# Will this change to a Trainium2 kernel pass its check?

The kernel runs 4 model parts in a row (deberta, fastc, griffin, zamba) on the 8 cores of one Trainium2 chip. It is written with Tile and Bass and kept as a source tree under src/, which a build step joins into one file. The check builds it, runs it in the instruction-level simulator with the race detector on, and compares the outputs with a reference. The source before the change passes.

## The change

~~~diff
--- a/src/common/clock.py
+++ b/src/common/clock.py
@@ -1,4 +1,5 @@
 def keep(g, bank, count):
     for _ in range(count):
-        g.nc.tensor.matmul(g.arena.bank(bank), lhsT=g.c.ones[:, 0:128], rhs=g.c.ones[:], start=True, stop=True)
+        last = g.nc.tensor.matmul(g.arena.bank(bank), lhsT=g.c.ones[:, 0:128], rhs=g.c.ones[:], start=True, stop=True)
+    return last
 
--- a/src/griffin/recur.py
+++ b/src/griffin/recur.py
@@ -10,7 +10,8 @@
     r, arena = g.griffin, g.arena
     made = g.sem.pe[0]
     bent, raised, rooted = g.sem.act[:3]
-    capped, squared, opened, fed, run_, mixed = g.sem.dve[:6]
+    squared, opened, fed, run_, mixed = g.sem.dve[:5]
+    capped, mixed_first = g.sem.pool[:2]
     done = {
         (made, 6): [r.us0[:], r.us1[:], r.w_gate[:], r.w_gate_tail[:], r.flat[:], g.c.ones[:], *arena.held(7)],
         (bent, 6): [r.half[:], *arena.held(0, 2, 4, 5)],
@@ -21,7 +22,8 @@
         (opened, 4): [r.u_own[:], r.tail_u[:]],
         (fed, 4): [],
         (run_, 4): [r.keep[:], r.feed[:]],
-        (mixed, 4): [r.gate[:], r.side_own[:], r.tail_side[:], r.mix[:], r.tail_mix[:]],
+        (mixed_first, 2): [r.gate[:], r.side_own[:], r.tail_side[:], r.mix[:], r.tail_mix[:]],
+        (mixed, 2): [r.gate[:], r.side_own[:], r.tail_side[:], r.mix[:], r.tail_mix[:]],
     }
     with g.tc.tile_critical(name="gr_recur", done=done):
         clock.keep(g, 7, 12)
@@ -29,8 +31,8 @@
             gates(g, piece, made)
         for h in range(2):
             bend(g, h, made, bent, raised)
-            shrink(g, h, bent, raised, capped, squared, opened)
-            trail(g, h, squared, opened, rooted, fed, run_, mixed)
+            shrink(g, h, bent, raised, capped, mixed_first, squared, opened)
+            trail(g, h, capped, squared, opened, rooted, fed, run_, (mixed_first, mixed))
 def gates(g, piece, made):
     pe, r, chunks = g.nc.tensor, g.griffin, PIECES[piece]
     us = (r.us0, r.us1)[piece]
@@ -62,19 +64,23 @@
     act.activation(r.keep[BLOCK, 0, HALVES[h]], r.keep[BLOCK, 0, HALVES[h]], ACT.Exp, scale=r.decay[BLOCK, 0:1], bias=r.decay[BLOCK, 0:1]).then_inc(raised, 1)
     act.wait_ge(bent, 3 * h + 3)
     act.activation(r.keep[TAIL_AT, 1, HALVES[h]], r.th[0:TAIL, HALVES[h]], ACT.Exp, scale=r.decay[0:TAIL, 2:3], bias=r.decay[0:TAIL, 2:3]).then_inc(raised, 1)
-def shrink(g, h, bent, raised, capped, squared, opened):
-    dve, r = g.nc.vector, g.griffin
+def shrink(g, h, bent, raised, capped, mixed_first, squared, opened):
+    dve, pool, r = g.nc.vector, g.nc.gpsimd, g.griffin
     inputs = ((r.gate[BLOCK, 0, HALVES[h]], flat(r.u_own)[BLOCK, HALVES[h]]), (r.th[TAIL_AT, HALVES[h]], flat(r.tail_u)[TAIL_AT, HALVES[h]]))
     for i, lanes in enumerate(LANES):
         keep = r.keep[lanes, i, HALVES[h]]
-        dve.wait_ge(raised, 2 * h + i + 1)
-        dve.tensor_scalar(keep, keep, 1.0, None, ALU.min).then_inc(capped, 1)
+        pool.wait_ge(raised, 2 * h + i + 1)
+        if n := 2 * h + i:
+            pool.wait_ge(capped, n)
+        if n == 2:
+            pool.wait_ge(mixed_first, 2)
+        pool.tensor_scalar(keep, keep, 1.0, None, ALU.min).then_inc(capped, 1)
         gate, u = inputs[i]
         dve.wait_ge(bent, 3 * h + 2 + i)
         dve.scalar_tensor_tensor(r.gate[lanes, i, HALVES[h]], gate, 1.0, u, ALU.add, ALU.mult).then_inc(opened, 1)
         dve.wait_ge(capped, 2 * h + i + 1)
         dve.tensor_tensor(r.feed[lanes, i, HALVES[h]], keep, keep, ALU.mult).then_inc(squared, 1)
-def trail(g, h, squared, opened, rooted, fed, run_, mixed):
+def trail(g, h, capped, squared, opened, rooted, fed, run_, mixed):
     act, dve, r = g.nc.scalar, g.nc.vector, g.griffin
     for i, lanes in enumerate(LANES):
         feed = r.feed[lanes, i, HALVES[h]]
@@ -91,7 +97,10 @@
         if h:
             dve.wait_ge(run_, i + 1)
         dve.tensor_tensor_scan(gate, keep, feed, first, ALU.mult, ALU.add).then_inc(run_, 1)
-        dve.wait_ge(run_, n + 1)
+        engine = dve if h else g.nc.gpsimd
+        engine.wait_ge(run_, n + 1)
+        if h == 0:
+            engine.wait_ge(*((mixed[0], 1) if i else (capped, 2)))
         side, mix = ((r.side_own, r.mix), (r.tail_side, r.tail_mix))[i]
-        dve.tensor_tensor(mix[lanes, HALVES[h]], gate, flat(side)[lanes, HALVES[h]], ALU.mult).then_inc(mixed, 1)
+        engine.tensor_tensor(mix[lanes, HALVES[h]], gate, flat(side)[lanes, HALVES[h]], ALU.mult).then_inc(mixed[h], 1)
 
--- a/src/zamba/close.py
+++ b/src/zamba/close.py
@@ -1,5 +1,5 @@
 from concourse import bass, mybir
-from src.common import stream
+from src.common import clock, stream
 from src.zamba.config import COLS, D, EPS, HEADS, T, V
 from src.zamba.enter import root_of
 from src.zamba.plan import W_O
@@ -50,8 +50,9 @@
     summed, closed = g.sem.pe[0], g.sem.dve[0]
     outs, y = ((z.outs0, z.y0), (z.outs1, z.y1))[q]
     total = g.arena.bank(2 * q)[:, 0:COLS]
-    done = {(summed, 1): [outs[:], g.c.eye[:]], (closed, 1): [y[:], z.x[:], z.root2[:], *g.arena.held(2 * q)]}
+    done = {(summed, 1): [outs[:], g.c.eye[:], g.c.ones[:], *g.arena.held(2 * q)], (closed, 1): [y[:], z.x[:], z.root2[:], *g.arena.held(2 * q)]}
     with g.tc.tile_critical(name=f"za_finish{q}", done=done):
+        clock.keep(g, 2 * q + 1, 8)
         for c in range(8):
             last = nc.tensor.matmul(total, lhsT=g.c.eye[:], rhs=outs[:, c, :], start=c == 0, stop=c == 7)
         last.then_inc(summed, 1)
--- a/src/zamba/mix.py
+++ b/src/zamba/mix.py
@@ -1,16 +1,18 @@
 from concourse import mybir
+from src.common import clock
 from src.zamba.config import HEADS, T
 from src.zamba.plan import G_O
 ACT, ALU = mybir.ActivationFunctionType, mybir.AluOpType
 def run(g):
     z, arena = g.zamba, g.arena
-    mixed = g.sem.pe[0]
+    mixed, warmed = g.sem.pe[:2]
     squared, gained = g.sem.act[:2]
     weighed, skipped = g.sem.dve[:2]
     gated = g.sem.pool[0]
     done = {
         (weighed, HEADS): [z.fade[:], z.link[:]],
         (mixed, HEADS): [z.v[:], z.w[:]],
+        (warmed, 1): [g.c.ones[:], *arena.held(4)],
         (skipped, HEADS): [z.u[:], z.skip[:], *arena.held(6, 7)],
         (gated, HEADS): [z.gate[:]],
         (squared, HEADS): [z.sq2[:]],
@@ -24,8 +26,10 @@
             if s < HEADS:
                 weigh(g, s, mixed, weighed)
                 mix(g, s, weighed, skipped, mixed)
+                last = clock.keep(g, 4, 2)
             if s:
                 finish(g, s - 1, mixed, skipped, gated, squared, gained)
+        last.then_inc(warmed, 1)
 def weigh(g, h, mixed, weighed):
     dve, z = g.nc.vector, g.zamba
     if h >= 2:
~~~

## Review

The diff changes recur.py, clock.py, close.py and mix.py. What waits and increments does the original recur.py hold on each engine in gates, bend and shrink?

~~~text
$ cat -n src/griffin/recur.py | sed -n '1,80p'
1	from concourse import mybir
2	from src.common import clock, stream
3	from src.griffin.config import CHUNKS, HALVES, MAIN, MINE, PIECES, SIDE_BY_SIDE, TAIL, TAIL_AT
4	from src.griffin.plan import W_U
5	ACT, ALU = mybir.ActivationFunctionType, mybir.AluOpType
6	BLOCK = slice(0, MAIN)
7	LANES = (BLOCK, TAIL_AT)
8	flat = lambda t: t[:].rearrange("p r t -> p (r t)")
9	def run(g):
10	    r, arena = g.griffin, g.arena
11	    made = g.sem.pe[0]
12	    bent, raised, rooted = g.sem.act[:3]
13	    capped, squared, opened, fed, run_, mixed = g.sem.dve[:6]
14	    done = {
15	        (made, 6): [r.us0[:], r.us1[:], r.w_gate[:], r.w_gate_tail[:], r.flat[:], g.c.ones[:], *arena.held(7)],
16	        (bent, 6): [r.half[:], *arena.held(0, 2, 4, 5)],
17	        (raised, 4): [r.th[:], r.decay[:]],
18	        (rooted, 4): [],
19	        (capped, 4): [],
20	        (squared, 4): [],
21	        (opened, 4): [r.u_own[:], r.tail_u[:]],
22	        (fed, 4): [],
23	        (run_, 4): [r.keep[:], r.feed[:]],
24	        (mixed, 4): [r.gate[:], r.side_own[:], r.tail_side[:], r.mix[:], r.tail_mix[:]],
25	    }
26	    with g.tc.tile_critical(name="gr_recur", done=done):
27	        clock.keep(g, 7, 12)
28	        for piece in range(2):
29	            gates(g, piece, made)
30	        for h in range(2):
31	            bend(g, h, made, bent, raised)
32	            shrink(g, h, bent, raised, capped, squared, opened)
33	            trail(g, h, squared, opened, rooted, fed, run_, mixed)
34	def gates(g, piece, made):
35	    pe, r, chunks = g.nc.tensor, g.griffin, PIECES[piece]
36	    us = (r.us0, r.us1)[piece]
37	    for h in range(2):
38	        for i in range(3):
39	            out = g.arena.bank(3 * h + i)[0 : MAIN if i < 2 else SIDE_BY_SIDE, 0 : 3 * MINE]
40	            for k in chunks:
41	                weights = r.w_gate[:, i, k, :] if i < 2 else r.w_gate_tail[:, k, :]
42	                at = (k - chunks[0]) * MINE
43	                last = pe.matmul(out, lhsT=weights, rhs=us[:, 3 * h : 3 * h + 3, at : at + MINE], start=k == 0, stop=i < 2 and k == CHUNKS - 1)
44	                if piece == h == 0 and i == 0:
45	                    stream.free(g, W_U + k, last)
46	                if piece == h == 0 and i == 1 and k == 0:
47	                    stream.arrived(g, last)
48	            if piece and i == 2:
49	                last = pe.matmul(out, lhsT=r.flat[:, 0:SIDE_BY_SIDE], rhs=g.c.ones[:, 0 : 3 * MINE], start=False, stop=True)
50	            if piece:
51	                last.then_inc(made, 1)
52	def bend(g, h, made, bent, raised):
53	    act, r = g.nc.scalar, g.griffin
54	    n = HALVES[h].stop - HALVES[h].start
55	    bank = lambda i: g.arena.bank(3 * h + i)[:, 0:n]
56	    for i, (out, src, bias) in enumerate(((r.keep[BLOCK, 0, HALVES[h]], bank(0)[BLOCK], r.half[BLOCK, 0:1]), (r.gate[BLOCK, 0, HALVES[h]], bank(1)[BLOCK], r.half[BLOCK, 1:2]))):
57	        act.wait_ge(made, 3 * h + i + 1)
58	        act.activation(out, src, ACT.Tanh, scale=0.5, bias=bias).then_inc(bent, 1)
59	    act.wait_ge(made, 3 * h + 3)
60	    act.activation(r.th[:, HALVES[h]], bank(2)[0:SIDE_BY_SIDE], ACT.Tanh, scale=0.5).then_inc(bent, 1)
61	    act.wait_ge(bent, 3 * h + 1)
62	    act.activation(r.keep[BLOCK, 0, HALVES[h]], r.keep[BLOCK, 0, HALVES[h]], ACT.Exp, scale=r.decay[BLOCK, 0:1], bias=r.decay[BLOCK, 0:1]).then_inc(raised, 1)
63	    act.wait_ge(bent, 3 * h + 3)
64	    act.activation(r.keep[TAIL_AT, 1, HALVES[h]], r.th[0:TAIL, HALVES[h]], ACT.Exp, scale=r.decay[0:TAIL, 2:3], bias=r.decay[0:TAIL, 2:3]).then_inc(raised, 1)
65	def shrink(g, h, bent, raised, capped, squared, opened):
66	    dve, r = g.nc.vector, g.griffin
67	    inputs = ((r.gate[BLOCK, 0, HALVES[h]], flat(r.u_own)[BLOCK, HALVES[h]]), (r.th[TAIL_AT, HALVES[h]], flat(r.tail_u)[TAIL_AT, HALVES[h]]))
68	    for i, lanes in enumerate(LANES):
69	        keep = r.keep[lanes, i, HALVES[h]]
70	        dve.wait_ge(raised, 2 * h + i + 1)
71	        dve.tensor_scalar(keep, keep, 1.0, None, ALU.min).then_inc(capped, 1)
72	        gate, u = inputs[i]
73	        dve.wait_ge(bent, 3 * h + 2 + i)
74	        dve.scalar_tensor_tensor(r.gate[lanes, i, HALVES[h]], gate, 1.0, u, ALU.add, ALU.mult).then_inc(opened, 1)
75	        dve.wait_ge(capped, 2 * h + i + 1)
76	        dve.tensor_tensor(r.feed[lanes, i, HALVES[h]], keep, keep, ALU.mult).then_inc(squared, 1)
77	def trail(g, h, squared, opened, rooted, fed, run_, mixed):
78	    act, dve, r = g.nc.scalar, g.nc.vector, g.griffin
79	    for i, lanes in enumerate(LANES):
80	        feed = r.feed[lanes, i, HALVES[h]]
~~~

The diff also adds clock.keep to mix.py of zamba. What does its loop order on each engine, and which banks and semaphores does it name?

~~~text
$ cat -n src/zamba/mix.py | sed -n '1,53p'
1	from concourse import mybir
2	from src.zamba.config import HEADS, T
3	from src.zamba.plan import G_O
4	ACT, ALU = mybir.ActivationFunctionType, mybir.AluOpType
5	def run(g):
6	    z, arena = g.zamba, g.arena
7	    mixed = g.sem.pe[0]
8	    squared, gained = g.sem.act[:2]
9	    weighed, skipped = g.sem.dve[:2]
10	    gated = g.sem.pool[0]
11	    done = {
12	        (weighed, HEADS): [z.fade[:], z.link[:]],
13	        (mixed, HEADS): [z.v[:], z.w[:]],
14	        (skipped, HEADS): [z.u[:], z.skip[:], *arena.held(6, 7)],
15	        (gated, HEADS): [z.gate[:]],
16	        (squared, HEADS): [z.sq2[:]],
17	        (gained, 1): [z.mg0[:]],
18	        (gained, 2): [z.mg1[:]],
19	        (gained, 3): [z.mg2[:]],
20	        (gained, HEADS): [z.mg3[:], z.m[:], z.cols[:]],
21	    }
22	    with g.tc.tile_critical(name="za_mix", done=done):
23	        for s in range(HEADS + 1):
24	            if s < HEADS:
25	                weigh(g, s, mixed, weighed)
26	                mix(g, s, weighed, skipped, mixed)
27	            if s:
28	                finish(g, s - 1, mixed, skipped, gated, squared, gained)
29	def weigh(g, h, mixed, weighed):
30	    dve, z = g.nc.vector, g.zamba
31	    if h >= 2:
32	        dve.wait_ge(mixed, h - 1)
33	    dve.tensor_tensor(z.w[:, h % 2, :], z.fade[:, h, :], z.link[:], ALU.mult).then_inc(weighed, 1)
34	def mix(g, h, weighed, skipped, mixed):
35	    pe, z = g.nc.tensor, g.zamba
36	    bank = g.arena.bank(6 + h % 2)[:, 0:T]
37	    pe.wait_ge(weighed, h + 1)
38	    if h >= 2:
39	        pe.wait_ge(skipped, h - 1)
40	    pe.matmul(bank, lhsT=z.v[:, h, 0, :], rhs=z.w[:, h % 2, 0:T], start=True, stop=False)
41	    pe.matmul(bank[:, 128:], lhsT=z.v[:, h, 1, :], rhs=z.w[:, h % 2, T:], start=False, stop=True).then_inc(mixed, 1)
42	def finish(g, h, mixed, skipped, gated, squared, gained):
43	    nc, z, m = g.nc, g.zamba, g.zamba.m[:, h % 2, :]
44	    nc.vector.wait_ge(mixed, h + 1)
45	    if h >= 2:
46	        nc.vector.wait_ge(squared, h - 1)
47	    nc.vector.scalar_tensor_tensor(m, z.u[:, h, :], z.skip[:, h : h + 1], g.arena.bank(6 + h % 2)[:, 0:T], ALU.mult, ALU.add).then_inc(skipped, 1)
48	    nc.gpsimd.wait_ge(skipped, h + 1)
49	    nc.gpsimd.tensor_tensor(m, m, z.gate[:, h, :], ALU.mult).then_inc(gated, 1)
50	    nc.scalar.wait_ge(gated, h + 1)
51	    out = (z.mg0, z.mg1, z.mg2, z.mg3)[h]
52	    nc.scalar.activation(out[:], m, ACT.Copy, scale=z.cols[:, G_O + h : G_O + h + 1]).then_inc(gained, 1)
53	    nc.scalar.activation(z.sq2[:, h, :], m, ACT.Square).then_inc(squared, 1)
~~~

close.py of zamba is changed too. Which banks does it use in finish and in the steps before, and what orders them?

~~~text
$ cat -n src/zamba/close.py | sed -n '1,59p'
1	from concourse import bass, mybir
2	from src.common import stream
3	from src.zamba.config import COLS, D, EPS, HEADS, T, V
4	from src.zamba.enter import root_of
5	from src.zamba.plan import W_O
6	ALU = mybir.AluOpType
7	def residual(g):
8	    y2 = g.y_all[2][0:T, :, :].rearrange("(q p) r d -> p q (r d)", p=128)
9	    g.nc.sync.dma_start(out=g.zamba.x[:], in_=y2[:, :, bass.ds(g.c.pid % 4 * COLS, COLS)])
10	def squares(g):
11	    nc, z, bank = g.nc, g.zamba, g.arena.bank(4)[:, 0:2]
12	    summed, filed = g.sem.pe[0], g.sem.dve[0]
13	    done = {(summed, 1): [z.sq2[:], g.c.ones[:]], (filed, 1): [z.sums2[:], *g.arena.held(4)]}
14	    with g.tc.tile_critical(name="za_squares2", done=done):
15	        for q in range(2):
16	            for h in range(HEADS):
17	                last = nc.tensor.matmul(bank[:, q : q + 1], lhsT=z.sq2[:, h, q * 128 : (q + 1) * 128], rhs=g.c.ones[:, 0:1], start=h == 0, stop=h == HEADS - 1)
18	        last.then_inc(summed, 1)
19	        nc.vector.wait_ge(summed, 1)
20	        nc.vector.tensor_copy(z.sums2[:], bank).then_inc(filed, 1)
21	def project(g, q):
22	    nc, z = g.nc, g.zamba
23	    summed, moved, kept = g.sem.pe[0], g.sem.act[0], g.sem.dve[0]
24	    out, banks = ((z.out0, (0, 1, 2, 3)), (z.out1, (5, 6, 7, 4)))[q]
25	    w, mg = [stream.slot(g, W_O + i) for i in range(2)], (z.mg0, z.mg1, z.mg2, z.mg3)
26	    done = {
27	        (summed, 4): [*(t[:] for t in mg), *(s[:] for s in w)],
28	        (moved, 2): [out[:], *g.arena.held(banks[0], banks[2])],
29	        (kept, 2): [out[:], *g.arena.held(banks[1], banks[3])],
30	    }
31	    with g.tc.tile_critical(name=f"za_out{q}", done=done):
32	        for h in range(HEADS):
33	            for n in range(4):
34	                at = h % 2 * D + n * 512
35	                last = nc.tensor.matmul(g.arena.bank(banks[n]), lhsT=mg[h][:, q * 128 : (q + 1) * 128], rhs=w[h // 2][:, at : at + 512], start=h == 0, stop=h == HEADS - 1)
36	                if h == HEADS - 1:
37	                    last.then_inc(summed, 1)
38	        for n in range(4):
39	            engine, copy, sem = (nc.vector, nc.vector.tensor_copy, kept) if n % 2 else (nc.scalar, nc.scalar.copy, moved)
40	            engine.wait_ge(summed, n + 1)
41	            copy(out[:, 2 * n : 2 * n + 2, :], g.arena.bank(banks[n]).rearrange("p (s c) -> p s c", s=2)).then_inc(sem, 1)
42	def root(g):
43	    z = g.zamba
44	    added, rooted = g.sem.dve[0], g.sem.pool[0]
45	    done = {(added, 2): [z.all_sums2[:]], (rooted, 1): [z.root2[:], g.c.root[:]]}
46	    with g.tc.tile_critical(name="za_root2", done=done):
47	        root_of(g, z.all_sums2[:], z.root2[:], V, EPS, added, rooted)
48	def finish(g, q):
49	    nc, z = g.nc, g.zamba
50	    summed, closed = g.sem.pe[0], g.sem.dve[0]
51	    outs, y = ((z.outs0, z.y0), (z.outs1, z.y1))[q]
52	    total = g.arena.bank(2 * q)[:, 0:COLS]
53	    done = {(summed, 1): [outs[:], g.c.eye[:]], (closed, 1): [y[:], z.x[:], z.root2[:], *g.arena.held(2 * q)]}
54	    with g.tc.tile_critical(name=f"za_finish{q}", done=done):
55	        for c in range(8):
56	            last = nc.tensor.matmul(total, lhsT=g.c.eye[:], rhs=outs[:, c, :], start=c == 0, stop=c == 7)
57	        last.then_inc(summed, 1)
58	        nc.vector.wait_ge(summed, 1)
59	        nc.vector.scalar_tensor_tensor(y[:], total, z.root2[:, q : q + 1], z.x[:, q, :], ALU.mult, ALU.add).then_inc(closed, 1)
~~~

The sections name their banks through arena.bank and arena.held. How does the arena place banks and what does held return?

~~~text
$ cat -n src/common/arena.py | sed -n '1,46p'
1	from types import SimpleNamespace
2	from concourse import bass, mybir
3	BF16 = mybir.dt.bfloat16
4	F32 = mybir.dt.float32
5	SIZE = {BF16: 2, F32: 4}
6	P = 128
7	CONSTS = (16512, 16512 + 5632)
8	WEIGHTS = (CONSTS[1], CONSTS[1] + 9 * 12288)
9	WORK = (WEIGHTS[1], 229344)
10	class Arena:
11	    def __init__(self, nc):
12	        self.nc, self.at, self.placed = nc, {}, {}
13	        self.slab = nc.alloc_sbuf_tensor("slab", [P, (WORK[1] - CONSTS[0]) // 4], F32)
14	        self.pairs = [nc.alloc_psum_tensor(f"pair{i}", [P, 1024], F32) for i in range(2)]
15	        self.singles = [nc.alloc_psum_tensor(f"bank{i}", [P, 512], F32) for i in range(4, 8)]
16	    def place(self, region, name, shape, dtype=BF16):
17	        at = self.at.setdefault(region, region[0])
18	        self.at[region] = at + -(-nbytes(shape, dtype) // 32) * 32
19	        assert self.at[region] <= region[1], f"{name}: region ends at {region[1]}, needs {self.at[region]}"
20	        return self.put(name, shape, dtype, at)
21	    def put(self, name, shape, dtype, at):
22	        tensor = self.nc.alloc_sbuf_tensor_at(name, list(shape), dtype, offset=at)
23	        self.placed[tensor.name] = tensor
24	        return tensor
25	    def lay(self, layer, plan, region):
26	        out = SimpleNamespace()
27	        for name, (at, shape, dtype) in plan.items():
28	            assert at % 32 == 0 and region[0] + at + nbytes(shape, dtype) <= region[1], f"{layer} {name}: {at} + {nbytes(shape, dtype)}"
29	            setattr(out, name, self.put(f"{layer}_{name}", shape, dtype, region[0] + at))
30	        return out
31	    def bank(self, i, dtype=F32):
32	        ap = self.pairs[i // 2][:, i % 2 * 512 : i % 2 * 512 + 512] if i < 4 else self.singles[i - 4][:]
33	        return ap if dtype == F32 else ap.bitcast(dtype)
34	    def pair(self, i, width):
35	        return self.pairs[i][:].rearrange("p (b n) -> p b n", b=2)[:, :, 0:width]
36	    def whole(self, ap):
37	        return self.placed[ap.tensor.name][:]
38	    def held(self, *banks):
39	        return [self.pairs[b // 2][:] if b < 4 else self.singles[b - 4][:] for b in banks]
40	def nbytes(shape, dtype):
41	    size = SIZE[dtype]
42	    for n in shape[1:]:
43	        size *= n
44	    return size
45	def recut(view, steps):
46	    return bass.AP(view.tensor, view.offset, steps)
~~~

The lines of recur.py up to 80 show each engine's waits in gates, bend and shrink. What order does the rest of trail impose?

~~~text
$ cat -n src/griffin/recur.py | sed -n '77,96p'
77	def trail(g, h, squared, opened, rooted, fed, run_, mixed):
78	    act, dve, r = g.nc.scalar, g.nc.vector, g.griffin
79	    for i, lanes in enumerate(LANES):
80	        feed = r.feed[lanes, i, HALVES[h]]
81	        act.wait_ge(squared, 2 * h + i + 1)
82	        act.activation(feed, feed, ACT.Sqrt, scale=-1.0, bias=1.0).then_inc(rooted, 1)
83	    for i, lanes in enumerate(LANES):
84	        n = 2 * h + i
85	        keep, gate, feed = (t[lanes, i, HALVES[h]] for t in (r.keep, r.gate, r.feed))
86	        dve.wait_ge(rooted, n + 1)
87	        dve.wait_ge(opened, n + 1)
88	        dve.scalar_tensor_tensor(feed, feed, 0.5, gate, ALU.mult, ALU.mult).then_inc(fed, 1)
89	        dve.wait_ge(fed, n + 1)
90	        first = r.gate[lanes, i, HALVES[0].stop - 1 : HALVES[0].stop] if h else 0.0
91	        if h:
92	            dve.wait_ge(run_, i + 1)
93	        dve.tensor_tensor_scan(gate, keep, feed, first, ALU.mult, ALU.add).then_inc(run_, 1)
94	        dve.wait_ge(run_, n + 1)
95	        side, mix = ((r.side_own, r.mix), (r.tail_side, r.tail_mix))[i]
96	        dve.tensor_tensor(mix[lanes, HALVES[h]], gate, flat(side)[lanes, HALVES[h]], ALU.mult).then_inc(mixed, 1)
~~~

The sources pass a done mapping of (semaphore, count) to tiles into tile_critical. Which docs pages describe tile_critical and done?

~~~text
$ grep -rnE 'tile_critical|done=|\bdone\b' docs
(library or docs, not printed)
~~~

The docs grep pointed to 02-tile.md lines 118 to 160. Hazards: Pool joining gr_recur may block or cycle, split mixed counts, lost run_ wait, Pool arithmetic on keep and mix, banks 4, 1 and 3. What do entry and done impose on an added engine?

~~~text
$ cat -n docs/trainium-docs/programming-models/02-tile.md | sed -n '112,172p'
(library or docs, not printed)
~~~

With done given, Tile makes body instructions wait for earlier work on their tensors, counts semaphores from entry, makes a tile wait for all its keys and leaves order inside the body to the kernel. What values do HALVES, TAIL_AT, TAIL, MAIN and SIDE_BY_SIDE have in griffin/config.py?

~~~text
$ cat -n src/griffin/config.py | sed -n '1,17p'
1	T, D, F = 512, 1024, 3072
2	OWN, HALF = 64, 256
3	IN = D // 2
4	KI, KD, KF = IN // 128, D // 128, F // 8 // 128
5	CHUNKS, Q, CUT = 10, 16, 7
6	MAIN, TAIL = Q * CUT, Q * (CHUNKS - CUT)
7	TAIL_AT = slice(64, 64 + TAIL)
8	SIDE_BY_SIDE = 64 + TAIL
9	ROWS, HALO, MINE = 104, 4, 96
10	HALVES = (slice(0, 288), slice(288, 512))
11	GROUPS = (range(0, 4), range(8, 10), range(4, 8))
12	PIECES = (range(0, 4), range(4, 10))
13	TAPS = 4
14	EPS = 1e-6
15	def spec(every, pair):
16	    wide = {f"griffin_w_{n}": (None, every) for n in ("r", "i", "mgate", "mup")}
17	    return wide | {f"griffin_{n}": (every,) for n in ("b_r", "b_i", "rate")} | {"griffin_w_mdown": (every, None)}
~~~

config.py lines 6 to 10 give lanes 0:112 and 64:112 and halves 0:288 and 288:512, so the two halves of mix, gate and keep share no bytes. Which docs lines say how the race detector treats back-to-back instructions on GpSimd?

~~~text
$ grep -rnE 'race detector|semaphore race|[Ss]ame[- ]engine|may finish out of order|GpSimd.*(min|tensor_scalar).*(not|only|support)' docs/trainium-docs
(library or docs, not printed)
~~~

The docs grep pointed to 04-gpsimd-engine.md line 145 on unwaited Pool pairs; which pairs of Pool instructions must be ordered by a wait?

~~~text
$ cat -n docs/trainium-docs/engines/04-gpsimd-engine.md | sed -n '100,155p'
(library or docs, not printed)
~~~

For raw Bass, lines 133 to 145 ask for a wait on the producer's semaphore where a Pool instruction reads partitions that another Q7 core wrote in the Pool instruction just before; the new waits on capped and mixed_first chain all Pool operations of gr_recur one after another. Which zamba lines use bank 4 or list it under a key before za_mix?

~~~text
$ grep -rnE '\.bank\(|\.held\(|\.pair\(|sem\.(pe|pool)|clock' src/zamba
src/zamba/mix.py:7:    mixed = g.sem.pe[0]
src/zamba/mix.py:10:    gated = g.sem.pool[0]
src/zamba/mix.py:14:        (skipped, HEADS): [z.u[:], z.skip[:], *arena.held(6, 7)],
src/zamba/mix.py:36:    bank = g.arena.bank(6 + h % 2)[:, 0:T]
src/zamba/mix.py:47:    nc.vector.scalar_tensor_tensor(m, z.u[:, h, :], z.skip[:, h : h + 1], g.arena.bank(6 + h % 2)[:, 0:T], ALU.mult, ALU.add).then_inc(skipped, 1)
src/zamba/close.py:11:    nc, z, bank = g.nc, g.zamba, g.arena.bank(4)[:, 0:2]
src/zamba/close.py:12:    summed, filed = g.sem.pe[0], g.sem.dve[0]
src/zamba/close.py:13:    done = {(summed, 1): [z.sq2[:], g.c.ones[:]], (filed, 1): [z.sums2[:], *g.arena.held(4)]}
src/zamba/close.py:23:    summed, moved, kept = g.sem.pe[0], g.sem.act[0], g.sem.dve[0]
src/zamba/close.py:28:        (moved, 2): [out[:], *g.arena.held(banks[0], banks[2])],
src/zamba/close.py:29:        (kept, 2): [out[:], *g.arena.held(banks[1], banks[3])],
src/zamba/close.py:35:                last = nc.tensor.matmul(g.arena.bank(banks[n]), lhsT=mg[h][:, q * 128 : (q + 1) * 128], rhs=w[h // 2][:, at : at + 512], start=h == 0, stop=h == HEADS - 1)
src/zamba/close.py:41:            copy(out[:, 2 * n : 2 * n + 2, :], g.arena.bank(banks[n]).rearrange("p (s c) -> p s c", s=2)).then_inc(sem, 1)
src/zamba/close.py:44:    added, rooted = g.sem.dve[0], g.sem.pool[0]
src/zamba/close.py:50:    summed, closed = g.sem.pe[0], g.sem.dve[0]
src/zamba/close.py:52:    total = g.arena.bank(2 * q)[:, 0:COLS]
src/zamba/close.py:53:    done = {(summed, 1): [outs[:], g.c.eye[:]], (closed, 1): [y[:], z.x[:], z.root2[:], *g.arena.held(2 * q)]}
src/zamba/links.py:7:    bank = g.arena.bank(3)[:, 0 : T + 128]
src/zamba/links.py:14:    bank = g.arena.bank(3)[:, 0 : T + 128]
src/zamba/links.py:23:        last = pe.matmul(g.arena.bank(6 + h // 2)[:, h % 2 * T : h % 2 * T + T], lhsT=z.sel[:, h, :], rhs=z.dt[:, 1, :], start=True, stop=True)
src/zamba/links.py:28:    bank = g.arena.bank(6 + h // 2)[:, h % 2 * T : h % 2 * T + T]
src/zamba/links.py:38:    bank = g.arena.bank(4 + h % 2, BF16)[:, 0:T].rearrange("p (q e) -> p q e", q=2)
src/zamba/links.py:47:    bank = g.arena.bank(4 + h % 2, BF16)[:, 0:T].rearrange("p (q e) -> p q e", q=2)
src/zamba/enter.py:2:from src.common import clock, stream
src/zamba/enter.py:9:    nc, z, bank = g.nc, g.zamba, g.arena.bank(4)[:, 0:2]
src/zamba/enter.py:10:    squared, summed, filed = g.sem.act[0], g.sem.pe[0], g.sem.dve[0]
src/zamba/enter.py:11:    done = {(squared, 1): [yt[:]], (summed, 1): [z.sq[:], z.ones[:]], (filed, 1): [z.sums[:], *g.arena.held(4)]}
src/zamba/enter.py:29:    made, swept, spreads, timed, linked, turned = g.sem.pe[:6]
src/zamba/enter.py:32:    rooted = g.sem.pool[0]
src/zamba/enter.py:42:        (scaled, 1 + BLOCKS + HEADS): [z.scale[:], z.gate[:], *arena.held(0)],
src/zamba/enter.py:46:        (masked, 3): [z.link[:], z.tri[:], *arena.held(2)],
src/zamba/enter.py:47:        (gapped, 2 * HEADS): arena.held(6, 7),
src/zamba/enter.py:50:        (valued, 2 * HEADS): [z.v[:], z.by[:], *arena.held(4, 5)],
src/zamba/enter.py:53:        clock.keep(g, 7, 12)
src/zamba/enter.py:90:    return g.arena.bank((n - 1) % 3)[:, 0:T] if n else g.arena.bank(3)[0:HEADS, 0:T]
src/zamba/enter.py:120:    nc, z, bank = g.nc, g.zamba, g.arena.bank(6)[:, 0:T]
src/zamba/enter.py:134:    out = g.arena.bank(4 + n % 2)[:, 0:T]
src/zamba/enter.py:144:    nc, z, bank = g.nc, g.zamba, g.arena.bank(7)
src/zamba/enter.py:158:    dve.tensor_copy(z.by[:].rearrange("p i q h -> p (i q h)"), g.arena.bank(7)[:, 0 : 4 * HEADS]).then_inc(stepped, 1)
src/zamba/load.py:26:    turned, raised = g.sem.pe[0], g.sem.act[0]
(42 lines in all)
~~~

Bank 4 is used before za_mix at enter.py lines 9 and 134 and links.py lines 38 and 47, and enter.py lists it at line 11 under filed at 1 and at line 50 under valued at 2*HEADS. Which engine makes the last read of bank 4 in links.py, and does its increment belong to valued?

~~~text
$ cat -n src/zamba/links.py | sed -n '34,50p'
34	    act.wait_ge(gapped, 2 * h + 2)
35	    act.activation(z.fade[:, h, :], z.fade[:, h, :], ACT.Exp).then_inc(faded, 1)
36	def values(g, h, curved, turned, valued):
37	    nc, z = g.nc, g.zamba
38	    bank = g.arena.bank(4 + h % 2, BF16)[:, 0:T].rearrange("p (q e) -> p q e", q=2)
39	    nc.tensor.wait_ge(curved, HEADS + 2)
40	    if h >= 2:
41	        nc.tensor.wait_ge(valued, 2 * (h - 1))
42	    for q in range(2):
43	        last = nc.tensor.transpose(bank[:, q, :], z.u[:, h, q * 128 : (q + 1) * 128], g.c.eye[:])
44	    last.then_inc(turned, 1)
45	def weigh_values(g, h, turned, valued):
46	    nc, z = g.nc, g.zamba
47	    bank = g.arena.bank(4 + h % 2, BF16)[:, 0:T].rearrange("p (q e) -> p q e", q=2)
48	    nc.vector.wait_ge(turned, h + 1)
49	    for q in range(2):
50	        nc.vector.tensor_scalar(z.v[:, h, q, :], bank[:, q, :], z.by[:, 0, q, h : h + 1], None, ALU.mult).then_inc(valued, 1)
~~~

links.py lines 48 to 50 show DVE reading bank 4 last with valued, in agreement with the key at enter.py line 50. Hazards weighed: Pool's wait chain, the lost DVE waits, shared columns, split counts, banks 4, 1 and 3. The lines read close each, save the placing of Pool's handshakes and the detector's same-engine rule. Does the changed kernel pass?

## Verdict

1. In gr_recur the change moves the min and the h=0 multiplies from DVE to Pool; it adds warming matmuls to za_mix and za_finish.
2. Lost waits: DVE no longer waits for raised, but bent (shrink line 73) guards gate and th, and capped guards keep. DVE drops the wait after each h=0 scan; Pool now waits run_ n+1, and the h=1 scan still waits run_ i+1 (line 92).
3. Pool instructions can overlap, so the waits between them weigh most. Waits on capped 1, capped 2, mixed_first 1, capped 2 with mixed_first 2, and capped 3 chain all six.
4. Cycle: Pool's h=0 multiplies need DVE scans, which need capped 1 and 2, issued earlier. ACT raises 3 and 4 without Pool's multiplies. No cycle. Where Tile puts Pool's handshakes was not read; likely harmless.
5. Memory: HALVES 0:288 and 288:512 are disjoint. The tiles of both multiplies stand under mixed_first 2 and mixed 2, each count exact.
6. The two h=0 increments of run_ on DVE, with waits on rooted, opened and fed between them but none on run_, resemble weighed in za_mix; the detector's rule was not read, likely ordered.
7. Bank 4: enter.py line 50 lists it under valued, whose last DVE reads are links.py line 50; warmed 1 guards later users. Banks 1 and 3 lie in the pairs that held(2q) lists; summed follows the warming on PE.
8. No hazard fires.

Forecast: passes.

## The check

~~~text
tile_stack_deberta_fastc_griffin_zamba.py: 42 modules, 2313 lines
Relative error of output 0 in the simulator: 3.128e-03
Relative error of output 1 in the simulator: 4.646e-03
Relative error of output 2 in the simulator: 1.416e-02
Relative error of output 3 in the simulator: 1.454e-02
1 passed
~~~

## What the pass rests on

The check answered that the changed kernel passes, with four relative errors of 1.454e-02 or less printed. The new crossing from DVE to Pool in trail is the scan's gate, which the Pool multiply of h=0 reads after run_. Does the check report a race when that wait is kept for h=1 but dropped for Pool?

In trail of src/griffin/recur.py the wait for run_ n+1 orders the DVE scan, which writes gate, before the multiply that reads the same gate columns. For h=0 that multiply is now on Pool; the remaining waits, capped 2 and mixed_first 1, count Pool's own increments and say nothing of the scan. Without the run_ wait for h=0, Pool can read gate while DVE has yet to scan it, and the race detector should report a RaceCondition on gr_gate between DVE and Pool.

~~~diff
--- a/src/griffin/recur.py
+++ b/src/griffin/recur.py
@@ -98,7 +98,8 @@
             dve.wait_ge(run_, i + 1)
         dve.tensor_tensor_scan(gate, keep, feed, first, ALU.mult, ALU.add).then_inc(run_, 1)
         engine = dve if h else g.nc.gpsimd
-        engine.wait_ge(run_, n + 1)
+        if h:
+            engine.wait_ge(run_, n + 1)
         if h == 0:
             engine.wait_ge(*((mixed[0], 1) if i else (capped, 2)))
         side, mix = ((r.side_own, r.mix), (r.tail_side, r.tail_mix))[i]
~~~

Data race: the race detector should stop the run with a RaceCondition on gr_gate, between the DVE scan or the multiply before it and the Pool multiply of h=0.

~~~text
tile_stack_deberta_fastc_griffin_zamba.py: 42 modules, 2314 lines
E   concourse.bass_interp.WorkerRaceCondition: Worker process crashed during simulation: 1 (exit code 1), 2 (exit code 1), 3 (exit code 1), 4 (exit code 1), 5 (exit code 1), 7 (exit code 1), 8 (exit code 1)
E   Worker 1 raised bass_rust.RaceCondition: Single-core race (core 0)
E   READ(timed_kernel/gr_gate_239) without proper synchronization with prior op WRITE(timed_kernel/gr_gate_239) which is DVE instruction #271, but this READ is only synchronized with DVE instructions through #270.
E   Prior Instruction I-2997 : DVE TensorScalarPtr wait:S[DMAHOSTGEN1_88]>=16 out=[dt.float32@timed_kernel/gr_gate_239_set:[[1024, 112], [1, 288]]] in=[dt.float32@timed_kernel/gr_gate_239_set:[[1024, 112], [1, 288]], 1, dt.bfloat16@timed_kernel/gr_u_own_227_set:[[768, 112], [1, 288]]] op0=AluOpType.add reverse0=False op1=AluOpType.mult reverse1=False apply_transpose=False is_tensor_scalar_addr=False is_scalar_tensor_tensor=True is_tensor_tensor_scan=False negate_second_output=False  update:S[dve1]++1 layer=timed_kernel
E   Current Instruction I-3017 :  PL TensorTensor wait:S[DMAHOSTGEN0_88]>=64 out=[dt.bfloat16@timed_kernel/gr_mix_231_set:[[512, 112], [1, 288]]] in=[dt.float32@timed_kernel/gr_gate_239_set:[[1024, 112], [1, 288]], dt.bfloat16@timed_kernel/gr_side_own_229_set:[[768, 112], [1, 288]]] op=AluOpType.mult  update:S[pool1]++1 layer=timed_kernel
E   Prior WRITE AP: PhysicalAccessPattern(ap=[[1024, 112], [1, 288]], offset=0, dtype=dt.float32, dynamic_ap_info=None, memref='timed_kernel/gr_gate_239', memsetref='timed_kernel/gr_gate_239_set', shape_register=None, bass_ap=None)
E   Current READ AP: PhysicalAccessPattern(ap=[[1024, 112], [1, 288]], offset=0, dtype=dt.float32, dynamic_ap_info=None, memref='timed_kernel/gr_gate_239', memsetref='timed_kernel/gr_gate_239_set', shape_register=None, bass_ap=None)
E   Shadow view of prior WRITE:2044
E   Shadow view of current READ:2044
E   Prior Instruction Traceback:
E     File "test_sim_stack_deberta_fastc_griffin_zamba.py", line 1161, in test_tile_stack_deberta_fastc_griffin_zamba
E       _rtest()
E     File "test_sim_stack_deberta_fastc_griffin_zamba.py", line 867, in test_tile_stack_deberta_fastc_griffin_zamba
E       _ret = tile_stack_deberta_fastc_griffin_zamba_kernel(tc, ins, outs)
E     File "src/main.py:26, in tile_stack_deberta_fastc_griffin_zamba_kernel
E       schedule__run(g)
E     File "src/schedule.py:36, in schedule__run
E       schedule__griffin(g)
E     File "src/schedule.py:96, in schedule__griffin
E       griffin_recur__run(g)
E     File "src/griffin/recur.py:34, in griffin_recur__run
E       griffin_recur__shrink(g, h, bent, raised, capped, mixed_first, squared, opened)
E     File "src/griffin/recur.py:80, in griffin_recur__shrink
E       dve.scalar_tensor_tensor(r.gate[lanes, i, griffin_config__HALVES[h]], gate, 1.0, u, griffin_recur__ALU.add, griffin_recur__ALU.mult).then_inc(opened, 1)
E   Current Instruction Traceback:
E     File "test_sim_stack_deberta_fastc_griffin_zamba.py", line 1161, in test_tile_stack_deberta_fastc_griffin_zamba
E       _rtest()
E     File "test_sim_stack_deberta_fastc_griffin_zamba.py", line 867, in test_tile_stack_deberta_fastc_griffin_zamba
E       _ret = tile_stack_deberta_fastc_griffin_zamba_kernel(tc, ins, outs)
E     File "src/main.py:26, in tile_stack_deberta_fastc_griffin_zamba_kernel
E       schedule__run(g)
E     File "src/schedule.py:36, in schedule__run
E       schedule__griffin(g)
E     File "src/schedule.py:96, in schedule__griffin
E       griffin_recur__run(g)
E     File "src/griffin/recur.py:35, in griffin_recur__run
E       griffin_recur__trail(g, h, capped, squared, opened, rooted, fed, run_, (mixed_first, mixed))
E     File "src/griffin/recur.py:106, in griffin_recur__trail
E       engine.tensor_tensor(mix[lanes, griffin_config__HALVES[h]], gate, griffin_recur__flat(side)[lanes, griffin_config__HALVES[h]], griffin_recur__ALU.mult).then_inc(mixed[h], 1)
E   caused by RuntimeError: in instruction I-3017: OpDebugInfo(OpDebugInfoData { op_name: None, tensorizer_id: None, filename: Some("tile_stack_deberta_fastc_griffin_zamba.py"), lineno: Some(1564), bass_funcname: Some("griffin_recur__trail"), kernel_name: Some("test_tile_stack_deberta_fastc_griffin_zamba:timed_kernel"), 
E   (The other workers' errors are in this exception's `raised`, and on stderr.)
1 failed
~~~

## Why

In src/griffin/recur.py the change moves the h=0 multiply of gate into mix from DVE to Pool, while the writes of gate in shrink and by the scan stay on DVE. Pool waits for run_ at n + 1, which the scan raises, before each of these multiplies, and the changed kernel passed. With that wait dropped for h=0 alone, worker 1 raised a RaceCondition: Pool's read of gr_gate was ordered only through DVE instruction #270, and #271 was shrink's write at line 80, which precedes the scan on DVE. The runs do not isolate the capped and mixed_first waits, the split mixed counts, or banks 4, 1 and 3. In these runs the multiply of gate held where its engine waited for the scan's run_ count, and failed where Pool read gate without that wait.

Read before the verdict: src/griffin/recur.py:1-80, src/zamba/mix.py:1-53, src/zamba/close.py:1-59, src/common/arena.py:1-46, src/griffin/recur.py:77-96, docs/trainium-docs/programming-models/02-tile.md:112-172, src/griffin/config.py:1-17, docs/trainium-docs/engines/04-gpsimd-engine.md:100-155, src/zamba/links.py:34-50.
